# Will this change to a Trainium2 kernel pass its check?

The kernel runs 3 model parts in a row (ditl, santa, persimmon) on the 8 cores of one Trainium2 chip. It is written with Tile and Bass and kept as a source tree under src/, which a build step joins into one file. The check builds it, runs it in the instruction-level simulator with the race detector on, and compares the outputs with a reference. The source before the change passes.

## The change

~~~diff
--- a/src/common/exchange.py
+++ b/src/common/exchange.py
@@ -9,8 +9,6 @@
     Due.total[key] = Due.total.get(key, 0) + inc
     if wait:
         cc.wait_inc(cc.sems[slot], Due.total.pop(key), acquire=[acquire], acquire_for_writing=list(sources))
-def settle(cc, slot, *dst):
-    cc.wait_inc(cc.sems[slot], Due.total.pop((id(cc), slot)), acquire=list(dst))
 def gather(cc, slot, dst, src, pattern, wait=True, acquire=None):
     inc = cc.remote_dma_broadcast_einops(dst, src, remote_sem=cc.sems[slot], repeat=pattern)
     _land(cc, slot, inc, wait, dst if acquire is None else acquire)
--- a/src/santa/ffn.py
+++ b/src/santa/ffn.py
@@ -2,50 +2,29 @@
 from src.common.section import section
 from src.common.types import ACT, ADD
 from src.santa import config as cfg
-def moving(m, g, k):
-    return getattr(m, f"h2s{g}" + "ab"[k // 8])[:, :, k % 8, :]
 def gelu(env, m, s, g, n, bank, bias):
     out = getattr(m, f"hid{g}{n // 2}")[:, n % 2, :].rearrange("p (t s i) -> p s t i", t=3, s=8)
     return env.nc.scalar.activation(out, bank[:, 0:384].rearrange("p (s t i) -> p s t i", s=8, t=3), ACT.Gelu_apprx_tanh, bias=m.cols[:, bias + n : bias + n + 1])
-def up_first(env, m, bias):
-    nc, a = env.nc, env.arena
-    ws = [env.stream.get(f"b_up{j}") for j in range(4)]
-    with section(env, "b_up1", 0) as s:
-        for half in range(2):
-            for n in range(4):
-                for k in range(8 * half, 8 * half + 8):
-                    last = nc.tensor.matmul(a.bank(4 + n)[:, 0:384], ws[k // 4][:, k % 4, n * 128 : (n + 1) * 128], moving(m, 1, k), start=k == 0, stop=k == cfg.KT - 1)
-                if half:
-                    nc.scalar.wait_ge(s.pe.sem, s.pe.up(last))
-                    s.act.up(gelu(env, m, s, 1, n, a.bank(4 + n), bias))
-                    s.free(s.act, *a.banks(4 + n))
-                    if n % 2:
-                        s.free(s.act, getattr(m, f"hid1{n // 2}"))
-                if half and n == 0:
-                    nc.gpsimd.wait_ge(s.pe.sem, s.pe.n)
-        env.stream.go(nc.tensor)
-        s.free(s.pe, m.h2s1a, m.h2s1b, *ws)
-        s.free(s.act, m.cols)
 def up(env, m, g, part, bias):
-    nc, a = env.nc, env.arena
+    nc, a, h2s = env.nc, env.arena, (m.h2s0, m.h2s1)[g]
     ws = [env.stream.get(f"b_up{j}") for j in range(4)]
     with section(env, f"b_up{g}{part}", part % 2) as s:
         groups = Groups(env, s, (4, 5))
         for n in (2 * part, 2 * part + 1):
             def matmuls(bank):
                 for k in range(cfg.KT):
-                    last = nc.tensor.matmul(bank[:, 0:384], ws[k // 4][:, k % 4, n * 128 : (n + 1) * 128], moving(m, g, k), start=k == 0, stop=k == cfg.KT - 1)
+                    last = nc.tensor.matmul(bank[:, 0:384], ws[k // 4][:, k % 4, n * 128 : (n + 1) * 128], h2s[:, :, k, :], start=k == 0, stop=k == cfg.KT - 1)
                 return last
             groups.run(matmuls, (nc.scalar, s.act, lambda bank: [gelu(env, m, s, g, n, bank, bias)]))
             s.free(s.act, a.psum[4 + n % 2])
         if g == 0 and part == 3:
             nc.scalar.preload_act_table(ACT.Exp)
         env.stream.go(nc.tensor)
-        s.free(s.pe, *(getattr(m, f"h2s{g}{h}") for h in "ab"), *ws)
+        s.free(s.pe, h2s, *ws)
         s.free(s.act, getattr(m, f"hid{g}{part}"), m.cols)
 def down(env, m, g, nb, between=None):
     nc, a, hids = env.nc, env.arena, [getattr(m, f"hid{g}{i}") for i in range(4)]
-    part = (m.part0, m.part1, m.part2, m.part0)[nb] if g else (m.part0, m.part1)[nb % 2]
+    part = (m.part0, m.part1, m.part2)[(4 - 4 * g + nb) % 3]
     ws = [env.stream.get(f"b_down{j}") for j in range(4)]
     with section(env, f"b_down{g}{nb}", nb % 2) as s:
         groups = Groups(env, s, (6, 7) if nb % 2 == 0 else (7, 6))
--- a/src/santa/layer.py
+++ b/src/santa/layer.py
@@ -39,11 +39,11 @@
     persimmon_weights.keys(env)
     warm.up(env, 16, 3)
     at = {name: env.pack_b.at[name][0] for name in env.pack_b.at}
-    with tc.collective(replica_groups=ALL, shared_outs=[env.y0_all[:, :, :], m.h2s1a[:], m.h2s1b[:]], sems=3) as cc:
+    with tc.collective(replica_groups=ALL, shared_outs=[env.y0_all[:, :, :], m.h2s1[:], m.h2s0[:]], sems=3) as cc:
         ditl.finish(env, cc, 1)
         out.run(env, m, x, (at["g_m"], at["b_m"]))
-        for slot, (dst, src) in ((0, (m.h2s1a, m.h2a)), (2, (m.h2s1b, m.h2b))):
-            exchange.gather(cc, slot, dst[:], src[:, 1], "R p k i -> S p R k i")
+        for slot, g, dst in ((0, 1, m.h2s1), (2, 0, m.h2s0)):
+            exchange.gather(cc, slot, dst[:], m.h2[:, g], "R p k i -> S p R k i")
     env.b_up = at["b_up"]
     persimmon.coefficients(env)
     persimmon.turn_keys(env)
@@ -63,16 +63,11 @@
         env.nc.sync.dma_start(out=env.outs[1][384 * g : 384 * g + 384, cols].rearrange("(r i) f -> r i f", i=48), in_=env.y1[g][nb])
 def block_1(env):
     tc, m, stream = env.tc, env.santa, env.stream
-    stream.behind(m.h2a, m.h2b)
+    stream.behind(m.h2)
     weights.down(env)
-    landing = [m.h2s0a[:], m.h2s0b[:], m.z0[:], m.z1[:], m.z2[:], m.z3[:], env.y1[1][0:2]]
-    with tc.collective(replica_groups=ALL, shared_outs=landing, sems=7) as cc:
-        ffn.up_first(env, m, env.b_up)
-        stream.pause()
-        for wait, (dst, src) in enumerate(((m.h2s0a, m.h2a), (m.h2s0b, m.h2b))):
-            exchange.gather(cc, 6, dst[:], src[:, 0], "R p k i -> S p R k i", wait=False)
-        exchange.settle(cc, 6, m.h2s0a[:], m.h2s0b[:])
-        for part in (2, 3):
+    landing = [m.z0[:], m.z1[:], m.z2[:], m.z3[:], env.y1[1][0:2]]
+    with tc.collective(replica_groups=ALL, shared_outs=landing, sems=6) as cc:
+        for part in range(4):
             ffn.up(env, m, 1, part, env.b_up)
             stream.pause()
         ditl.store(env, (0,))
--- a/src/santa/ln.py
+++ b/src/santa/ln.py
@@ -28,10 +28,9 @@
         eng.wait_ge(s.pe.sem, n)
         for k in range(8 * (b // 2) + 5 * (b % 2), 8 * (b // 2) + (5, 8)[b % 2]):
             gain, bias = (m.cols[:, i + k : i + k + 1] for i in cols)
-            out, src = (m.h2a, m.h2b)[k // 8][:, :, k % 8, :], banks[k].rearrange("p (g i) -> p g i", g=2)[:, :, 0:48]
+            out, src = m.h2[:, :, k, :], banks[k].rearrange("p (g i) -> p g i", g=2)[:, :, 0:48]
             if b % 2 == 0:
                 s.dve.up(nc.vector.tensor_scalar(out=out, in0=src, scalar1=gain, scalar2=bias, op0=MUL, op1=ADD))
             else:
                 s.act.up(nc.scalar.activation(out, src, ACT.Identity, bias=bias, scale=gain))
-        s.free((s.dve, s.act)[b % 2], (m.h2a, m.h2b)[b // 2])
 
--- a/src/santa/out.py
+++ b/src/santa/out.py
@@ -32,8 +32,8 @@
         s.free(s.pe, m.brow, *a.banks(4, 5, 6, 7))
         ln.second(env, m, s, cols, warm.pace(env, 3))
         s.free(s.pe, m.xn2, c.ident, c.ones, c.blocks, *a.banks(2))
-        s.free(s.dve, m.x1, m.xn2, m.work, m.cols, c.power3, *a.banks(0, 2))
-        s.free(s.act, m.cols, *a.banks(0, 2))
+        s.free(s.dve, m.x1, m.xn2, m.work, m.cols, m.h2, c.power3, *a.banks(0, 2))
+        s.free(s.act, m.h2, m.cols, *a.banks(0, 2))
         s.free(s.pool, c.power3, c.minus_half)
 def add_bias(env, m):
     nc, a = env.nc, env.arena
--- a/src/santa/plan.py
+++ b/src/santa/plan.py
@@ -32,13 +32,11 @@
     "mix1": ([128, 2, 384], BF16, A + 68 * KB + 512),
     "x1": ([128, 2048], F32, A + 12 * KB),
     "xn2": ([128, 2048], BF16, A + 20 * KB),
-    "h2a": ([128, 2, 8, 48], BF16, A + 24 * KB),
-    "h2b": ([128, 2, 8, 48], BF16, A + 25 * KB + 512),
-    **{f"h2s{g}{h}": ([128, 8, 8, 48], BF16, A + (52 - 12 * g + 6 * i) * KB) for g in range(2) for i, h in enumerate("ab")},
+    "h2": ([128, 2, 16, 48], BF16, A + 24 * KB),
+    "h2s1": ([128, 8, 16, 48], BF16, A + 40 * KB),
+    "h2s0": ([128, 8, 16, 48], BF16, A + 52 * KB),
     **{f"hid{g}{i}": ([128, 2, 384], BF16, A + (28 + 6 * g) * KB + 1536 * i) for g in range(2) for i in range(4)},
-    "part0": ([128, 3, 512], BF16, A + 20 * KB),
-    "part1": ([128, 3, 512], BF16, A + 23 * KB),
-    "part2": ([128, 3, 512], BF16, A),
+    **{f"part{i}": ([128, 3, 512], BF16, A + (20, 23, 76)[i] * KB) for i in range(3)},
     **{f"z{i}": ([128, 3, 512], BF16, A + (64 + 3 * i) * KB) for i in range(4)},
     **{f"y{i}": ([128, 512], BF16, A + (4 + i) * KB) for i in range(4)},
 }
~~~

## Review

The change merges the h2 halves into one tile, moves part2 to A + 76 KB and moves the h2s0 gather earlier. How does src/santa/layer.py order the sections?

~~~text
$ cat -n src/santa/layer.py | sed -n '1,80p'
1	from src.common import exchange, warm
2	from src.common.types import ALL
3	from src.ditl import layer as ditl
4	from src.persimmon import layer as persimmon
5	from src.persimmon import weights as persimmon_weights
6	from src.santa import attention, ffn, fold, ln, out, plan, qkv, weights
7	def load(env):
8	    env.santa = env.arena.table("b", plan.TABLE)
9	    env.pack_b = fold.load(env, env.santa)
10	    env.nc.vector.memset(env.santa.mixes[:], 0.0)
11	def early(env):
12	    nc, m = env.nc, env.santa
13	    env.pack_b.turn(nc, env.arena.bank(3), env.consts.ident)
14	    fold.bias(env, m)
15	    weights.out(env, range(4))
16	def attention_half(env):
17	    tc, m, x = env.tc, env.santa, env.ditl.y
18	    with tc.collective(replica_groups=ALL, shared_outs=[m.xs0[:], m.xs1[:], m.kvs[:], m.mixes[:]], sems=4) as cc:
19	        warm.up(env, 2, 7)
20	        ln.first(env, m, x)
21	        exchange.gather(cc, 0, m.xs1[:], m.xt[:, 1], "R p k i -> S p R k i")
22	        env.pack_b.out(env.nc, m.cols[:], "b_q", "b_m")
23	        fold.bias_out(env, m)
24	        qkv.keys_values(env, m)
25	        exchange.gather(cc, 1, m.kvs[:], m.kv[:], "R p k t -> S p R k t")
26	        exchange.gather(cc, 2, m.xs0[:], m.xt[:, 0], "R p k i -> S p R k i")
27	        out.load(env, m)
28	        persimmon.load(env)
29	        env.stream.behind(m.xt, m.kv)
30	        weights.out(env, range(4, 8))
31	        weights.up(env, (0, 1))
32	        warm.up(env, 24, 3)
33	        qkv.later(env, m)
34	        attention.run(env, m)
35	        for g, mix in ((1, m.mix1), (0, m.mix0)):
36	            exchange.scatter(cc, 3, m.mixes[:, :, :, 64 * g : 64 * g + 48], mix[:], "R p h (S i) -> S p R h i", wait=g == 0, acquire=m.mixes[:])
37	    env.stream.behind(m.mix0, m.mix1)
38	    weights.up(env, (2, 3))
39	    persimmon_weights.keys(env)
40	    warm.up(env, 16, 3)
41	    at = {name: env.pack_b.at[name][0] for name in env.pack_b.at}
42	    with tc.collective(replica_groups=ALL, shared_outs=[env.y0_all[:, :, :], m.h2s1a[:], m.h2s1b[:]], sems=3) as cc:
43	        ditl.finish(env, cc, 1)
44	        out.run(env, m, x, (at["g_m"], at["b_m"]))
45	        for slot, (dst, src) in ((0, (m.h2s1a, m.h2a)), (2, (m.h2s1b, m.h2b))):
46	            exchange.gather(cc, slot, dst[:], src[:, 1], "R p k i -> S p R k i")
47	    env.b_up = at["b_up"]
48	    persimmon.coefficients(env)
49	    persimmon.turn_keys(env)
50	    out.add_bias(env, m)
51	    warm.up(env, 4, 3)
52	def down(env, cc, slot, g, nb, between=None):
53	    m = env.santa
54	    part = ffn.down(env, m, g, nb, between)
55	    exchange.scatter(cc, slot, getattr(m, f"z{nb}")[:], part[:], "R (S i) t f -> S (R i) t f", i=16)
56	def add_up(env, cc, slot, g, nb, which):
57	    m, dst = env.santa, env.y1[g][nb]
58	    y = ffn.add_up(env, m, g, nb, which, env.persimmon.work if g else None)
59	    exchange.to_core_0(env, cc, slot, [dst[r] for r in range(8)], y, dst)
60	def store(env, g, nb):
61	    cols = slice(nb * 512, (nb + 1) * 512)
62	    with exchange.on_core_0(env):
63	        env.nc.sync.dma_start(out=env.outs[1][384 * g : 384 * g + 384, cols].rearrange("(r i) f -> r i f", i=48), in_=env.y1[g][nb])
64	def block_1(env):
65	    tc, m, stream = env.tc, env.santa, env.stream
66	    stream.behind(m.h2a, m.h2b)
67	    weights.down(env)
68	    landing = [m.h2s0a[:], m.h2s0b[:], m.z0[:], m.z1[:], m.z2[:], m.z3[:], env.y1[1][0:2]]
69	    with tc.collective(replica_groups=ALL, shared_outs=landing, sems=7) as cc:
70	        ffn.up_first(env, m, env.b_up)
71	        stream.pause()
72	        for wait, (dst, src) in enumerate(((m.h2s0a, m.h2a), (m.h2s0b, m.h2b))):
73	            exchange.gather(cc, 6, dst[:], src[:, 0], "R p k i -> S p R k i", wait=False)
74	        exchange.settle(cc, 6, m.h2s0a[:], m.h2s0b[:])
75	        for part in (2, 3):
76	            ffn.up(env, m, 1, part, env.b_up)
77	            stream.pause()
78	        ditl.store(env, (0,))
79	        for nb in range(4):
80	            down(env, cc, nb, 1, nb)
~~~

The change places its santa tiles in src/santa/plan.py by offset from A. Which tiles lie between A + 20 KB and A + 80 KB?

~~~text
$ cat -n src/santa/plan.py | sed -n '1,80p'
1	from src.common.types import BF16, F32, KB
2	A = 4 * KB
3	T = A + 196 * KB
4	TABLE = {
5	    "wf": ([128, 8, 512], BF16, A + 44 * KB),
6	    "ga": ([128, 2, 2, 8], BF16, A + 58 * KB + 512),
7	    "ga32": ([128, 2, 2, 8], F32, A + 58 * KB + 576),
8	    "fold": ([128, 2, 256], F32, A + 59 * KB),
9	    "rows": ([44, 128], BF16, A + 96 * KB),
10	    "cols": ([128, 44], F32, T + 6688),
11	    "bias": ([128, 4], F32, T + 6880),
12	    "work": ([128, 64], F32, A + 8 * KB),
13	    "brow": ([128, 1024], BF16, A),
14	    "xn": ([128, 1024], BF16, A + 6 * KB),
15	    "xt": ([128, 2, 8, 48], BF16, A + 40 * KB),
16	    "xs0": ([128, 8, 8, 48], BF16, A + 12 * KB),
17	    "xs1": ([128, 8, 8, 48], BF16, A + 18 * KB),
18	    "kv": ([128, 2, 96], BF16, A + 42 * KB),
19	    "kvs": ([128, 8, 2, 96], BF16, A + 64 * KB),
20	    "q": ([128, 2, 768], BF16, A + 28 * KB),
21	    "kt": ([128, 768], BF16, A + 31 * KB),
22	    "vt": ([128, 768], BF16, A + 32 * KB + 512),
23	    "v": ([128, 6, 128], BF16, A + 34 * KB),
24	    "mixes": ([128, 8, 2, 128], BF16, A + 36 * KB),
25	    "p": ([128, 3, 768], BF16, A + 18 * KB),
26	    "pt": ([128, 2, 768], BF16, A + 24 * KB),
27	    "mixq": ([128, 2, 128], BF16, A + 52 * KB),
28	    "nm": ([128, 12], F32, A + 52 * KB + 512),
29	    "sums": ([128, 12], F32, A + 52 * KB + 576),
30	    "rec": ([128, 12], F32, A + 52 * KB + 640),
31	    "mix0": ([128, 2, 384], BF16, A + 67 * KB),
32	    "mix1": ([128, 2, 384], BF16, A + 68 * KB + 512),
33	    "x1": ([128, 2048], F32, A + 12 * KB),
34	    "xn2": ([128, 2048], BF16, A + 20 * KB),
35	    "h2a": ([128, 2, 8, 48], BF16, A + 24 * KB),
36	    "h2b": ([128, 2, 8, 48], BF16, A + 25 * KB + 512),
37	    **{f"h2s{g}{h}": ([128, 8, 8, 48], BF16, A + (52 - 12 * g + 6 * i) * KB) for g in range(2) for i, h in enumerate("ab")},
38	    **{f"hid{g}{i}": ([128, 2, 384], BF16, A + (28 + 6 * g) * KB + 1536 * i) for g in range(2) for i in range(4)},
39	    "part0": ([128, 3, 512], BF16, A + 20 * KB),
40	    "part1": ([128, 3, 512], BF16, A + 23 * KB),
41	    "part2": ([128, 3, 512], BF16, A),
42	    **{f"z{i}": ([128, 3, 512], BF16, A + (64 + 3 * i) * KB) for i in range(4)},
43	    **{f"y{i}": ([128, 512], BF16, A + (4 + i) * KB) for i in range(4)},
44	}
~~~

Those lines showed A = 4 KB, h2s0 and h2s1 spanning A + 40 to A + 64 KB, and z tiles from A + 64 to A + 76 KB. The hazards are part2 at A + 76 KB against other tables, h2s0 landing earlier, and slot and queue order. What does block_1 do after line 80?

~~~text
$ cat -n src/santa/layer.py | sed -n '78,120p'
78	        ditl.store(env, (0,))
79	        for nb in range(4):
80	            down(env, cc, nb, 1, nb)
81	            stream.pause()
82	            if nb == 0:
83	                ditl.store(env, (2,))
84	            else:
85	                persimmon.load_projection(env, nb - 1)
86	            if nb > 1:
87	                add_up(env, cc, 2 + nb, 1, nb - 2, nb % 2)
88	def block_0(env):
89	    tc, m, c, stream = env.tc, env.santa, env.persimmon, env.stream
90	    with tc.collective(replica_groups=ALL, shared_outs=[c.hs[:], c.xr[:], env.y1[1][2:4], m.z0[:], m.z1[:]], sems=6) as cc:
91	        ffn.up(env, m, 0, 0, env.b_up)
92	        stream.pause()
93	        ditl.store(env, (1, 3))
94	        add_up(env, cc, 1, 1, 2, 1)
95	        ffn.up(env, m, 0, 1, env.b_up)
96	        stream.pause()
97	        persimmon.load_values(env, (0,))
98	        add_up(env, cc, 2, 1, 3, 0)
99	        ffn.up(env, m, 0, 2, env.b_up)
100	        stream.pause()
101	        persimmon.norm(env)
102	        persimmon.share(env, cc, 0, 5)
103	        ffn.up(env, m, 0, 3, env.b_up)
104	        stream.pause()
105	        persimmon.project(env)
106	        persimmon.load_values(env, (1, 2))
107	        persimmon.rotate(env)
108	        down(env, cc, 3, 0, 0)
109	        stream.pause()
110	        persimmon.load_output(env)
111	        store(env, 1, 0)
112	        down(env, cc, 4, 0, 1)
113	        stream.pause()
114	        store(env, 1, 1)
115	        store(env, 1, 2)
116	        persimmon.score(env)
117	    with tc.collective(replica_groups=ALL, shared_outs=[c.mixes[:], c.ys[:], m.z2[:], m.z3[:], env.y1[0][:, :, :, :]], sems=8) as cc:
118	        down(env, cc, 2, 0, 2, persimmon.exponents(env))
119	        stream.pause()
120	        store(env, 1, 3)
~~~

The santa plan showed tiles as offsets from A and T. Which tiles of src/common are placed by KB, including the stream slots, so that A + 76 KB can be compared with them?

~~~text
$ grep -rnE 'KB|place\(|\.table\(' src/common
src/common/arena.py:1:from src.common.types import F32, KB, P
src/common/arena.py:2:SLAB = 207 * KB
src/common/arena.py:12:    def place(self, name, shape, dtype, at):
src/common/arena.py:21:            setattr(out, name, self.place(f"{layer}_{name}", shape, dtype, at))
src/common/stream.py:1:from src.common.types import BF16, KB
src/common/stream.py:2:SLOT = 8 * KB
src/common/stream.py:4:RING = 104 * KB
src/common/stream.py:5:CACHE = 80 * KB
src/common/stream.py:26:        t = self.env.arena.place(f"w_{name}", shape, BF16, at)
src/common/consts.py:2:from src.common.types import ADD, AX, BF16, F32, KB, P, POW
src/common/consts.py:4:    **{f"power{i}": ([P, 2], F32, 207 * KB - 256 + 32 * i) for i in range(4)},
src/common/consts.py:24:    nc, c = env.nc, env.arena.table("const", TABLE)
src/common/types.py:15:KB = 1024
~~~

That listing showed SLOT, RING and CACHE in src/common/stream.py. How does the stream place its slots, and how does it order its loads after the tiles given to behind?

~~~text
$ cat -n src/common/stream.py | sed -n '1,60p'
1	from src.common.types import BF16, KB
2	SLOT = 8 * KB
3	SLOTS = 12
4	RING = 104 * KB
5	CACHE = 80 * KB
6	class Stream:
7	    def __init__(self, env):
8	        self.env, self.loads = env, {}
9	        self.sems = [env.tc.alloc_semaphore(f"slot{i}") for i in range(SLOTS + 3)]
10	        self.gate, self.held = env.tc.alloc_semaphore("gate"), 0
11	        self.paused = env.tc.alloc_semaphore("paused")
12	    def behind(self, *sources):
13	        sp = self.env.nc.sync
14	        with self.env.tc.tile_critical(name="behind", done={(self.paused, 1): [t[:] for t in sources]}):
15	            sp.clobber_nop([sp.lower_ap(t[:]) for t in sources])
16	            sp.nop().then_inc(self.paused, 1)
17	    def pause(self):
18	        self.held += 1
19	        with self.env.tc.tile_critical(name="pause", done={(self.paused, 1): []}):
20	            self.env.nc.sync.wait_ge(self.gate, self.held)
21	            self.env.nc.sync.nop().then_inc(self.paused, 1)
22	    def go(self, engine):
23	        engine.nop().then_inc(self.gate, 1)
24	    def load(self, name, shape, srcs, slot):
25	        at = RING + slot * SLOT if slot < SLOTS else CACHE + (slot - SLOTS) * SLOT
26	        t = self.env.arena.place(f"w_{name}", shape, BF16, at)
27	        parts, done, sem = srcs(t), {}, self.sems[slot]
28	        with self.env.tc.tile_critical(name=f"load_{name}", done=done):
29	            for view, src in parts:
30	                self.env.nc.sync.dma_start(out=view, in_=src).then_inc(sem, 16)
31	            done[(sem, 16 * len(parts))] = [t[:]]
32	        self.loads[name] = t
33	        return t
34	    def get(self, name):
35	        return self.loads[name]
~~~

src/common/stream.py puts slots 12 to 14 from CACHE = 80 KB, and part2 at A + 76 KB with A = 4 KB is also 80 KB, so part2 shares bytes with slot 12. src/santa/layer.py line 39 calls persimmon_weights.keys. Into which slots does src/persimmon/weights.py load the keys, values, output and projection weights?

~~~text
$ cat -n src/persimmon/weights.py | sed -n '1,60p'
1	def keys(env):
2	    w = env.ins["persimmon_k_past"].rearrange("b h s d -> (b h s d)").rearrange("(g p f) -> p g f", p=128, f=512)
3	    for j in range(3):
4	        env.stream.load(f"c_k{j}", [128, 8, 512], lambda t, j=j: [(t[:], w[:, 8 * j : 8 * j + 8, :])], slot=12 + j)
5	def values(env, js):
6	    w = env.ins["persimmon_v_past"].rearrange("b h s d -> (b h s d)").rearrange("(g p f) -> p g f", p=128, f=512)
7	    for j in js:
8	        env.stream.load(f"c_v{j}", [128, 8, 512], lambda t, j=j: [(t[:], w[:, 8 * j : 8 * j + 8, :])], slot=8 + j)
9	def projection(env, i):
10	    n = "qkv"[i]
11	    env.stream.load(f"c_w{n}", [128, 16, 256], lambda t: [(t[:], env.ins[f"persimmon_w_{n}"].rearrange("(p k) c -> p k c", k=16))], slot=9 + i)
12	def out(env):
13	    env.stream.load("c_o", [128, 16, 256], lambda t: [(t[:], env.ins["persimmon_w_o"].rearrange("(k p) c -> p k c", p=128))], slot=11)
~~~

src/persimmon/weights.py lines 1 to 4 load c_k0 to c_k2 into slots 12 to 14, so c_k0 holds 80 to 88 KB and part2 falls on its first 3 KB. Which lines of src/persimmon read c_k?

~~~text
$ grep -rnE 'c_k|turn_keys|def |c\.kt|_AT|80 \*|CACHE' src/persimmon
src/persimmon/proj.py:4:def run(env, m):
src/persimmon/layer.py:4:def load(env):
src/persimmon/layer.py:7:def coefficients(env):
src/persimmon/layer.py:10:def turn_keys(env):
src/persimmon/layer.py:12:def load_projection(env, i):
src/persimmon/layer.py:14:def load_values(env, js):
src/persimmon/layer.py:16:def load_output(env):
src/persimmon/layer.py:18:def norm(env):
src/persimmon/layer.py:21:def share(env, cc, slot, slot2):
src/persimmon/layer.py:25:def project(env):
src/persimmon/layer.py:29:def rotate(env):
src/persimmon/layer.py:31:def score(env):
src/persimmon/layer.py:36:def exponents(env):
src/persimmon/layer.py:38:def weigh(env):
src/persimmon/layer.py:41:def mix(env, cc, slot):
src/persimmon/layer.py:43:def output(env, cc, slot):
src/persimmon/layer.py:47:def finish(env):
src/persimmon/values.py:4:def run(env, m):
src/persimmon/ln.py:6:def run(env, m, x):
src/persimmon/weights.py:1:def keys(env):
src/persimmon/weights.py:4:        env.stream.load(f"c_k{j}", [128, 8, 512], lambda t, j=j: [(t[:], w[:, 8 * j : 8 * j + 8, :])], slot=12 + j)
src/persimmon/weights.py:5:def values(env, js):
src/persimmon/weights.py:9:def projection(env, i):
src/persimmon/weights.py:12:def out(env):
src/persimmon/scores.py:4:def run(env, m):
src/persimmon/scores.py:9:            kr, bank = env.stream.get(f"c_k{j}"), a.bank(j)
src/persimmon/prepare.py:4:def load(env, m):
src/persimmon/prepare.py:15:def coefficients(env, m):
src/persimmon/rotate.py:4:def run(env, m):
src/persimmon/rotate.py:33:def place(env, m):
src/persimmon/softmax.py:4:def maxima(env, m):
src/persimmon/softmax.py:17:def exponents(env, m, s):
src/persimmon/softmax.py:20:def spread(env, m):
src/persimmon/out.py:4:def base(env, m):
src/persimmon/out.py:6:def run(env, m):
src/persimmon/keys.py:4:def turn(env, m, banks=(0, 1, 2, 3)):
src/persimmon/keys.py:6:    with section(env, "c_keys") as s:
src/persimmon/keys.py:9:            kr = env.stream.get(f"c_k{n // 4}")
src/persimmon/keys.py:11:            def matmuls(bank):
~~~

src/persimmon/scores.py line 9 and src/persimmon/keys.py line 9 fetch the c_k tiles. Does the score matmul use the c_k tiles in place, or a copy elsewhere?

~~~text
$ cat -n src/persimmon/scores.py | sed -n '1,40p'
1	from src.common import warm
2	from src.common.section import section
3	from src.common.types import ADD, AX, MUL
4	def run(env, m):
5	    nc, c, a = env.nc, env.consts, env.arena
6	    with section(env, "c_scores", 1) as s:
7	        done = []
8	        for j in range(3):
9	            kr, bank = env.stream.get(f"c_k{j}"), a.bank(j)
10	            warm.one(env, 3)
11	            for g in range(8):
12	                for k in range(4):
13	                    at = (4 * g + k) * 16
14	                    last = nc.tensor.matmul(bank[:, at : at + 16], kr[:, g, k * 128 : (k + 1) * 128], m.qm[:, 8 * j + g].rearrange("p k n -> p (k n)"), start=True, stop=True)
15	            done.append(s.pe.up(last))
16	            s.free(s.pe, kr)
17	        for j in range(3):
18	            sel = m.sel[:, 64 * j : 64 * j + 64, :]
19	            nc.vector.wait_ge(s.pe.sem, done[j])
20	            n = s.dve.up(nc.vector.tensor_tensor(out=sel, in0=a.bank(j).rearrange("p (k n) -> p k n", n=8), in1=c.eight[:].unsqueeze(1).broadcast_to([128, 64, 8]), op=MUL))
21	            nc.vector.wait_ge(s.dve.sem, n)
22	            s.dve.up(nc.vector.tensor_reduce(out=m.s9[:, 8 * j : 8 * j + 8, 0:8], in_=sel.rearrange("p (g k) n -> p g k n", g=8), axis=AX, op=ADD))
23	        s.free(s.pe, m.qm, c.ones, c.blocks, *a.banks(0, 2))
24	        s.free(s.dve, m.sel, m.s9, c.eight, *a.banks(0, 2))
~~~

scores.py line 14 reads c_k0 for all eight g, so part2 writes likely spoil c_k0. Do the pages in docs/ say what happens when a tensor placed over another is written and the older one is read later?

~~~text
$ grep -rnE 'clobber|stale|uninit|overlap|alloc_sbuf_tensor_at|owner' docs
(library or docs, not printed)
~~~

The listing of docs pointed to docs/trainium-docs/programming-models/02-tile.md lines 154 to 160, of which line 154 speaks of aliases on shared bytes; whether a read after another's write is reported was not shown. What rules do the lines around them give?

~~~text
$ cat -n docs/trainium-docs/programming-models/02-tile.md | sed -n '145,172p'
(library or docs, not printed)
~~~

For sections with done=, line 154 of the page counts as aliases two tensors that alloc_sbuf_tensor_at placed on shared bytes under different names (not a tensor with an SBTensorHandle of one's own); for code beyond the body of such a section, and where the body begins and ends, Tile orders accesses to them as it would overlapping accesses to a single tensor, even if the bytes differ. A race is therefore unlikely, and the lines shown hold no refusal of alias reads. Does any line of lib/concourse speak of a check on reading SBUF held by another tensor?

~~~text
$ grep -rnE 'different tensor|other tensor|last writer|last_writer|written by|wrong tensor|check_alias|ReadOf|bad read|overwritten|owning tensor|was written' lib/concourse
(library or docs, not printed)
~~~

The listing of lib/concourse pointed to bass_interp_rust.pyi line 462, a setting for reads of unwritten bytes or of another tensor's bytes. Is that setting on by default in the simulator, and what does its comment cover?

~~~text
$ cat -n lib/concourse/bass_interp_rust.pyi | sed -n '448,475p'
(library or docs, not printed)
~~~

Lines 461 to 463 of that stub describe a setting, True by default, under which a read raises if its bytes are unwritten or were last written through another tensor. Does the run stop at the score matmuls on c_k0, whose first 3 KB part2 overwrites, with a bad read?

## Verdict

1. The change merges the h2 tiles, gathers h2s0 in the earlier collective, replaces up_first by up, and moves part2 from A to A + 76 KB.
2. Merge: h2 fills A + 24 to 27 KB; h2s1 and h2s0 keep A + 40 to 64 KB. src/santa/out.py lines 35 and 36 gain frees of h2 at the dve and act counts. The alias ordering of 02-tile.md line 154 likely closes this.
3. Counts: in the collective with sems=3, slots 0 and 2 each carry one gather and ditl.finish is given slot 1; block_1 uses slots 0 to 5 of six. Each up section has one go and one pause. No deadlock was found, though the collective's entry handshake was not opened.
4. Early landing: older tiles on the bytes of h2s0 likely are ordered as aliases.
5. part2: A = 4 KB, so it starts at 80 KB, which is CACHE in src/common/stream.py line 5, slot 12. weights.keys loads c_k0 there, 8 KB, before block_1.
6. The new index picks part2 for g=1, nb=2 and for g=0, nb=1. Both copies come before persimmon.score at src/santa/layer.py line 116. scores.py line 14 then reads c_k0 for g 0 to 7; the first 3 KB, g 0 to 2, now hold part2. The persimmon lines that name c_k show no reload.
7. Alias ordering likely covers these accesses, so likely no race. The read check of bass_interp_rust.pyi lines 461 to 463, on by default, raises on bytes last written through another tensor: bad read weighs most.

Forecast: bad read.

## The check

~~~text
tile_stack_ditl_santa_persimmon.py: 50 modules, 1858 lines
E   concourse.bass_interp.WorkerFailure: Worker process crashed during simulation: 1 (exit code 1), 2 (exit code 1), 3 (exit code 1), 4 (exit code 1), 6 (exit code 1), 8 (exit code 1)
E   Worker 1 raised RuntimeError: Attempt to read data for sbuf tensor timed_kernel/w_c_k0_2638 (id: 197) accessed memory that's potentially conflicting with
E     - timed_kernel/b_part2_1369 (debug: Some(OpDebugInfo(OpDebugInfoData { op_name: None, tensorizer_id: None, filename: Some("tile_stack_ditl_santa_persimmon.py"), lineno: Some(36), bass_funcname: Some("common_arena__Arena.place"), kernel_name: Some("test_tile_stack_ditl_santa_persimmon:timed_kernel"), 
E    [len(self.mem_ids) = 210]
E   caused by RuntimeError: in instruction I-5177: OpDebugInfo(OpDebugInfoData { op_name: None, tensorizer_id: None, filename: Some("tile_stack_ditl_santa_persimmon.py"), lineno: Some(1163), bass_funcname: Some("persimmon_scores__run"), kernel_name: Some("test_tile_stack_ditl_santa_persimmon:timed_kernel"), 
E   (The other workers' errors are in this exception's `raised`, and on stderr.)
1 failed
~~~

## Finding the cause

The output showed the read of c_k0 in persimmon/scores.py raising over b_part2, as slot 12 at 80 KB shares part2's bytes. A new place for part2 is wanted; A + 46 KB holds h2s1 and persimmon px. Where in src/persimmon are px, sel, rec, u, t and qkv written and read?

~~~text
$ grep -rnE 'm\.(px|sel|rec|u|t|qkv|qd|ys|t2)\b' src/persimmon
src/persimmon/proj.py:19:        dst, both = m.qkv[:].rearrange("p i h d -> p (i h d)"), a.bank(2)[0:48, :]
src/persimmon/proj.py:23:        s.free(s.dve, m.qkv, m.bias, *a.banks(2))
src/persimmon/layer.py:46:    exchange.to_core_0(env, cc, slot, [m.ys[:, r, :] for r in range(8)], m.y[:], m.ys[:])
src/persimmon/values.py:14:            last = nc.tensor.matmul(sums[:, 0:192].rearrange("p (g n) -> p g n", n=8), c.ones[:], m.px[:, :, i, :], start=i == 0, stop=i == 8)
src/persimmon/values.py:15:        last = nc.tensor.matmul(sums[:, 192:384].rearrange("p (g n) -> p g n", n=8), c.ones[:], m.px[:, :, 8, :], start=False, stop=True, skip_group_check=True)
src/persimmon/values.py:20:                rhs = m.px[:, g, 2 * i : 2 * i + 2, :].rearrange("p k n -> p (k n)")
src/persimmon/values.py:29:        n = s.dve.up(nc.vector.reciprocal(m.rec[:], sums[:, 0:192]))
src/persimmon/values.py:31:        n = s.dve.up(tt(out=m.vp[:], in0=sums[0:64, 192:384], in1=m.rec[0:64], op=MUL))
src/persimmon/values.py:39:            s.dve.up(tt(out=m.u[half(i)].rearrange("p (g n) -> p g n", n=8), in0=src, in1=m.rec[half(i)].rearrange("p (g n) -> p g n", n=8), op=MUL))
src/persimmon/values.py:41:        n = s.dve.up(tt(out=m.u[0:64], in0=m.u[0:64], in1=m.vp[:], op=ADD))
src/persimmon/values.py:46:                last = nc.tensor.matmul(out[half(h), 48 * pair : 48 * pair + 48], c.stack[:], m.u[:, at:192:4], start=True, stop=True)
src/persimmon/values.py:49:        s.free(s.pe, m.v, m.px, m.u, c.ident, c.ones, c.blocks, c.stack, *a.banks(0, 2))
src/persimmon/values.py:50:        s.free(s.dve, m.rec, m.vp, m.u, *a.banks(0, 2))
src/persimmon/ln.py:16:        t = m.t[:].rearrange("p (k t) -> p k t", k=16)
src/persimmon/ln.py:21:        s.free(s.dve, *x, m.xn, m.work, m.t, m.h, m.gb, m.power, *a.banks(0))
src/persimmon/scores.py:18:            sel = m.sel[:, 64 * j : 64 * j + 64, :]
src/persimmon/scores.py:24:        s.free(s.dve, m.sel, m.s9, c.eight, *a.banks(0, 2))
src/persimmon/rotate.py:6:    v, rot, t2 = m.qkv[:], m.rot[:], m.t2[:]
src/persimmon/rotate.py:23:        s.dve.up(tt(out=m.qd[:], in0=q4, in1=r[:, 0:4].unsqueeze(2).unsqueeze(3).broadcast_to([48, 4, 2, 64]), op=MUL))
src/persimmon/rotate.py:31:        s.free(s.dve, m.qkv, m.rot, m.t2, m.ss, m.qd, m.newc, m.cf, m.sf, c.parity)
src/persimmon/rotate.py:38:            last = nc.tensor.transpose(t[:, h, :], m.qd[:, h].rearrange("p a d -> p (a d)"), c.ident[0:48, 0:48])
src/persimmon/rotate.py:48:        s.free(s.pe, m.qd, m.newc, c.ident, c.pairs, *a.banks(0, 2))
src/persimmon/softmax.py:26:            s.dve.up(nc.vector.tensor_tensor(out=m.px[:, g, 0:8, :], in0=wide[:, g], in1=c.eight[:].unsqueeze(1).unsqueeze(1).broadcast_to([128, 12, 8, 8]), op=MUL))
src/persimmon/softmax.py:27:        s.dve.up(nc.vector.tensor_tensor(out=m.px[:, :, 8, :], in0=m.p9[:, :, 8:9].broadcast_to([128, 24, 8]), in1=c.first8[:].unsqueeze(1).broadcast_to([128, 24, 8]), op=MUL))
src/persimmon/softmax.py:28:        s.free(s.dve, m.p9, m.px, c.eight, c.first8)
~~~

The order of the last sections was seen only to line 120 of src/santa/layer.py, before the change. What now runs after persimmon.score, and in which order do exponents, weigh and the downs of group 0 follow?

~~~text
$ cat -n src/santa/layer.py | sed -n '60,135p'
60	def store(env, g, nb):
61	    cols = slice(nb * 512, (nb + 1) * 512)
62	    with exchange.on_core_0(env):
63	        env.nc.sync.dma_start(out=env.outs[1][384 * g : 384 * g + 384, cols].rearrange("(r i) f -> r i f", i=48), in_=env.y1[g][nb])
64	def block_1(env):
65	    tc, m, stream = env.tc, env.santa, env.stream
66	    stream.behind(m.h2)
67	    weights.down(env)
68	    landing = [m.z0[:], m.z1[:], m.z2[:], m.z3[:], env.y1[1][0:2]]
69	    with tc.collective(replica_groups=ALL, shared_outs=landing, sems=6) as cc:
70	        for part in range(4):
71	            ffn.up(env, m, 1, part, env.b_up)
72	            stream.pause()
73	        ditl.store(env, (0,))
74	        for nb in range(4):
75	            down(env, cc, nb, 1, nb)
76	            stream.pause()
77	            if nb == 0:
78	                ditl.store(env, (2,))
79	            else:
80	                persimmon.load_projection(env, nb - 1)
81	            if nb > 1:
82	                add_up(env, cc, 2 + nb, 1, nb - 2, nb % 2)
83	def block_0(env):
84	    tc, m, c, stream = env.tc, env.santa, env.persimmon, env.stream
85	    with tc.collective(replica_groups=ALL, shared_outs=[c.hs[:], c.xr[:], env.y1[1][2:4], m.z0[:], m.z1[:]], sems=6) as cc:
86	        ffn.up(env, m, 0, 0, env.b_up)
87	        stream.pause()
88	        ditl.store(env, (1, 3))
89	        add_up(env, cc, 1, 1, 2, 1)
90	        ffn.up(env, m, 0, 1, env.b_up)
91	        stream.pause()
92	        persimmon.load_values(env, (0,))
93	        add_up(env, cc, 2, 1, 3, 0)
94	        ffn.up(env, m, 0, 2, env.b_up)
95	        stream.pause()
96	        persimmon.norm(env)
97	        persimmon.share(env, cc, 0, 5)
98	        ffn.up(env, m, 0, 3, env.b_up)
99	        stream.pause()
100	        persimmon.project(env)
101	        persimmon.load_values(env, (1, 2))
102	        persimmon.rotate(env)
103	        down(env, cc, 3, 0, 0)
104	        stream.pause()
105	        persimmon.load_output(env)
106	        store(env, 1, 0)
107	        down(env, cc, 4, 0, 1)
108	        stream.pause()
109	        store(env, 1, 1)
110	        store(env, 1, 2)
111	        persimmon.score(env)
112	    with tc.collective(replica_groups=ALL, shared_outs=[c.mixes[:], c.ys[:], m.z2[:], m.z3[:], env.y1[0][:, :, :, :]], sems=8) as cc:
113	        down(env, cc, 2, 0, 2, persimmon.exponents(env))
114	        stream.pause()
115	        store(env, 1, 3)
116	        persimmon.weigh(env)
117	        persimmon.mix(env, cc, 0)
118	        add_up(env, cc, 4, 0, 0, 0)
119	        store(env, 0, 0)
120	        down(env, cc, 3, 0, 3)
121	        stream.pause()
122	        add_up(env, cc, 5, 0, 1, 1)
123	        persimmon.output(env, cc, 1)
124	        add_up(env, cc, 6, 0, 2, 0)
125	        add_up(env, cc, 7, 0, 3, 1)
126	        stream.pause()
127	        store(env, 0, 1)
128	        persimmon.finish(env)
129	        store(env, 0, 2)
130	        store(env, 0, 3)
~~~

The old placement at A is an alternative. Does the changed src/ hold further tiles at A + 40 to A + 52 KB?

~~~text
$ grep -rnE 'A \+ \(?(4[0-9]|5[0-2])\b|hid\{|part\{|h2s|gate|wf|z\{|z[01]"' src
src/ditl/layer.py:22:    mod.load_gates(env, m)
src/ditl/layer.py:56:        mod.gate(env, m, 0, 0)
src/ditl/layer.py:62:    mod.gate(env, m, 1, 0)
src/ditl/plan.py:9:    "cond": ([1, 128], BF16, A + 40 * KB),
src/ditl/plan.py:10:    "th": ([1, 128], F32, A + 41 * KB),
src/ditl/plan.py:11:    "srow": ([1, 128], BF16, A + 42 * KB),
src/ditl/plan.py:22:    **{f"hid{i}": ([128, 8, 128], BF16, A + (28 + 2 * i) * KB) for i in range(4)},
src/ditl/plan.py:23:    "wf": ([128, 3, 8, 128], BF16, A + 28 * KB),
src/ditl/plan.py:31:    "q": ([128, 2, 2, 8, 64], BF16, A + 44 * KB),
src/ditl/plan.py:32:    "k": ([128, 2, 2, 8, 64], BF16, A + 48 * KB),
src/ditl/plan.py:33:    "v": ([128, 8, 2, 65], BF16, A + 52 * KB),
src/ditl/plan.py:42:    "gate0": ([128, 1024], F32, A + 68 * KB),
src/ditl/plan.py:43:    "gate1": ([128, 1024], F32, A + 72 * KB),
src/ditl/plan.py:45:    "z0": ([8, 2048], BF16, A + 84 * KB),
src/ditl/plan.py:46:    "z1": ([8, 4096], BF16, A + 88 * KB),
src/ditl/plan.py:47:    "bgate": ([1, 2, 1024], BF16, A + 96 * KB),
src/ditl/mod.py:9:def load_gates(env, m):
src/ditl/mod.py:11:        env.nc.sync.dma_start(out=m.bgate[:, g, :], in_=env.ins["ditl_b_mod"][first : first + 1024].unsqueeze(0))
src/ditl/mod.py:53:def gate(env, m, g, which):
src/ditl/mod.py:55:    out = (m.gate0, m.gate1)[g]
src/ditl/mod.py:56:    with section(env, f"a_gate{g}", which) as s:
src/ditl/mod.py:60:            n = s.pe.up(nc.tensor.matmul(bank, c.ones[0:1, :], m.bgate[:, g, half * 512 : (half + 1) * 512], start=False, stop=True))
src/ditl/mod.py:63:        s.free(s.pe, m.z1, m.bgate, c.ones, *a.banks(4, 5))
src/ditl/attention.py:59:        read.append(s.dve.up(nc.vector.tensor_reduce(out=m.mx[:, g, 2 * p : 2 * p + 2], in_=pair, axis=AX, op=MAX, negate=True)))
src/ditl/ffn.py:7:    return [getattr(m, f"hid{i}") for i in range(4)]
src/ditl/ffn.py:51:            out.residual(env, m, s, m.y, m.x1, cols, banks[i], m.gate1)
src/ditl/ffn.py:54:        s.free(s.dve, m.tmp, m.x1, m.gate1, m.y, work, *a.banks(0, 5))
src/ditl/qkv.py:25:                s.dve.up(nc.vector.tensor_scalar(out=m.wf[:, :, k, :], in0=w[:, :, k, :], scalar1=scale, scalar2=None, op0=MUL))
src/ditl/qkv.py:27:                s.act.up(nc.scalar.activation(m.wf[:, :, k, :], w[:, :, k, :], ACT.Copy, scale=scale))
src/ditl/qkv.py:41:        s.free(s.dve, w, m.sh, m.cols, m.bm1, m.wf, m.qkb, m.vrow, *a.banks(6))
src/ditl/qkv.py:42:        s.free(s.act, w, m.cols, m.wf)
src/ditl/qkv.py:49:            last = nc.tensor.matmul(ps, m.wf[:, i, k, :], self.xs[:, :, k, :], start=k == 0, stop=k == 7)
src/ditl/qkv.py:67:                    last = nc.tensor.matmul(ps[64 * r : 64 * r + 64, 128 * j : 128 * j + 128], self.xs[:, 2 * j + r, k, :], m.wf[:, V, k, :], start=False, stop=k == 7, skip_group_check=True)
src/ditl/qkv.py:72:    s.free(s.pe, m.wf, xs, m.vrow, env.consts.ones, *env.arena.banks(*banks))
src/ditl/qkv.py:93:    s.free(s.pe, m.wf, m.xs1)
src/ditl/out.py:6:def residual(env, m, s, out, x, cols, bank, gate):
src/ditl/out.py:9:    n = s.dve.up(nc.vector.tensor_tensor(out=m.tmp[:, cols], in0=bank, in1=gate[:, cols], op=MUL))
src/ditl/out.py:24:            residual(env, m, s, m.x1, m.x, cols, bank, m.gate0)
src/ditl/out.py:27:        s.free(s.dve, m.tmp, m.x, m.x1, m.gate0, m.work, *a.banks(0, 6))
src/ditl/pipeline.py:26:            self.read[i % 2] = self.maxed = s.dve.up(nc.vector.tensor_reduce(out=dst, in_=src, axis=AX, op=MAX, negate=True))
(78 lines in all)
~~~

softmax.py lines 26 to 27 write px, at A + 46 KB, from spread, which weigh calls after down(0, 2); sel is written in scores. hs ends at A + 41.5 KB. part2 at A + 46 to A + 49 KB would follow the h2s1 reads and precede px. Does that placement let the check end without an error?

Worker 1 raised at the scores matmul because w_c_k0 was read while b_part2 had last written some of its bytes. src/santa/plan.py puts part2 at A + 76 KB, and A is 4 KB, so it begins at 80 KB, the CACHE constant of src/common/stream.py line 5, which is slot 12. src/persimmon/weights.py loads c_k0 there, and src/persimmon/keys.py turns it in place before block_1. ffn.down then copies its result into part2 at group 1, nb 2, and again at group 0, nb 1, both ahead of persimmon.score. src/persimmon/scores.py line 14 reads c_k0 for g 0 to 2, the 3 KB that part2 covers. The changed line is the part row of plan.py, with offset 76.

~~~diff
--- a/src/santa/plan.py
+++ b/src/santa/plan.py
@@ -36,7 +36,7 @@
     "h2s1": ([128, 8, 16, 48], BF16, A + 40 * KB),
     "h2s0": ([128, 8, 16, 48], BF16, A + 52 * KB),
     **{f"hid{g}{i}": ([128, 2, 384], BF16, A + (28 + 6 * g) * KB + 1536 * i) for g in range(2) for i in range(4)},
-    **{f"part{i}": ([128, 3, 512], BF16, A + (20, 23, 76)[i] * KB) for i in range(3)},
+    **{f"part{i}": ([128, 3, 512], BF16, A + (20, 23, 46)[i] * KB) for i in range(3)},
     **{f"z{i}": ([128, 3, 512], BF16, A + (64 + 3 * i) * KB) for i in range(4)},
     **{f"y{i}": ([128, 512], BF16, A + (4 + i) * KB) for i in range(4)},
 }
~~~

The check likely passes. The part2 tile then shares bytes with h2s1, last read by the up sections before the first write to part2, and with px, written after the scatter of group 0, nb 1. The three-tile rotation and the earlier h2s0 gather both stay.

~~~text
tile_stack_ditl_santa_persimmon.py: 50 modules, 1858 lines
Relative error of output 0 in the simulator: 2.409e-03
Relative error of output 1 in the simulator: 4.772e-03
Relative error of output 2 in the simulator: 5.056e-03
1 passed
~~~

## Why

In src/santa/plan.py the change puts part2 at A + 76 KB; with A = 4 KB that is 80 KB, the CACHE offset in src/common/stream.py where slot 12 begins. src/persimmon/weights.py loads c_k0 into that slot ahead of block_1. ffn.down writes part2 at group 1, nb 2 and at group 0, nb 1, both ahead of the read of c_k0 in src/persimmon/scores.py. Worker 1 raised on that read, naming w_c_k0 and b_part2. The patch changed only the offset, 76 to 46, and the check passed, which isolates the placement; the runs do not separate the two writes.

Here part2 failed on bytes of c_k0, filled before its writes and read after them without a reload, and held at A + 46 KB and, before the change, at A, both clear of slot 12.

Read before the verdict: src/santa/layer.py:1-80, src/santa/plan.py:1-80, src/santa/layer.py:78-120, src/common/stream.py:1-60, src/persimmon/weights.py:1-60, src/persimmon/scores.py:1-40, docs/trainium-docs/programming-models/02-tile.md:145-172, lib/concourse/bass_interp_rust.pyi:448-475.
